# Will this change to a Trainium2 kernel pass its check?

The kernel runs 3 model parts in a row (ditl, santa, persimmon) on the 8 cores of one Trainium2 chip. It is written with Tile and Bass and kept as a source tree under src/, which a build step joins into one file. The check builds it, runs it in the instruction-level simulator with the race detector on, and compares the outputs with a reference. The source before the change passes.

## The change

~~~diff
--- a/src/common/attend.py
+++ /dev/null
@@ -1,65 +0,0 @@
-from src.common.types import ACT, AX, BF16, MAX
-TURNED = slice(448, 512)
-class Unit:
-    def __init__(self, scores, turn, shift, keys, weigh, norm, after=None):
-        self.scores, self.turn, self.shift, self.keys, self.weigh, self.norm, self.after = scores, turn, shift, keys, weigh, norm, after
-class Pipeline:
-    def __init__(self, env, s, scale):
-        self.env, self.nc, self.s, self.scale = env, env.nc, s, scale
-        self.read, self.freed = [0, 0], [0, 0]
-        self.pairs = self.tiles = self.copied = 0
-    def out(self, k):
-        return self.env.arena.bank(6 + k % 2)
-    def score(self, unit, i):
-        nc, s, p = self.nc, self.s, self.pairs % 2
-        self.pairs += 1
-        nc.tensor.wait_ge(s.dve.sem, self.read[p])
-        last, src, dst = unit.scores[i](self.env.arena.bank(2 * p, 2))
-        nc.vector.wait_ge(s.pe.sem, s.pe.up(last))
-        self.read[p] = self.maxed = s.dve.up(nc.vector.tensor_reduce(out=dst, in_=src, axis=AX, op=MAX, negate=True))
-    def turn(self, unit, k):
-        nc, s, t = self.nc, self.s, self.out(k)[:, TURNED].bitcast(BF16)
-        nc.tensor.wait_ge(s.dve.sem, self.maxed)
-        nc.tensor.wait_ge(s.act.sem, self.copied)
-        nc.vector.wait_ge(s.pe.sem, s.pe.up(unit.turn(t)))
-        self.ready = s.dve.up(unit.shift(t))
-    def run(self, units):
-        nc, s = self.nc, self.s
-        for i in range(len(units[0].scores)):
-            self.score(units[0], i)
-        self.turn(units[0], 0)
-        late = None
-        for k, unit in enumerate(units):
-            after, n = units[k + 1] if k + 1 < len(units) else None, len(unit.keys)
-            tiles = list(range(len(after.scores))) if after else []
-            for i in tiles[:2]:
-                self.score(after, i)
-            at = dict(zip((min(1, n - 1), min(3, n - 1)), tiles[2:]))
-            nc.tensor.wait_ge(s.dve.sem, self.ready)
-            exps = []
-            for j in range(n):
-                b = self.tiles % 2
-                self.tiles += 1
-                nc.tensor.wait_ge(s.act.sem, self.freed[b])
-                last, src, dst = unit.keys[j](self.env.arena.bank(4 + b))
-                nc.scalar.wait_ge(s.pe.sem, s.pe.up(last))
-                self.freed[b] = s.act.up(nc.scalar.activation(dst, src, ACT.Exp, scale=self.scale))
-                exps.append(self.freed[b])
-                if j in at:
-                    self.score(after, at.pop(j))
-                if j == 1 and late:
-                    late()
-                    late, self.copied = None, s.act.n
-                if j:
-                    nc.tensor.wait_ge(s.act.sem, exps[j - 1])
-                    unit.weigh(j - 1, self.out(k))
-            nc.tensor.wait_ge(s.act.sem, exps[-1])
-            nc.vector.wait_ge(s.pe.sem, s.pe.up(unit.weigh(n - 1, self.out(k))))
-            unit.norm(s, self.out(k))
-            if unit.after:
-                late = lambda unit=unit, bank=self.out(k), n=s.dve.n: unit.after(s, bank, n)
-            if after:
-                self.turn(after, k + 1)
-        if late:
-            late()
-
--- a/src/ditl/attention.py
+++ b/src/ditl/attention.py
@@ -1,4 +1,4 @@
-from src.common.attend import Pipeline, Unit
+from src.ditl.pipeline import Pipeline, Unit
 from src.common.section import section
 from src.common.types import AX, BF16, MUL
 from src.ditl import config as cfg
--- /dev/null
+++ b/src/ditl/pipeline.py
@@ -0,0 +1,65 @@
+from src.common.types import ACT, AX, BF16, MAX
+TURNED = slice(448, 512)
+class Unit:
+    def __init__(self, scores, turn, shift, keys, weigh, norm, after=None):
+        self.scores, self.turn, self.shift, self.keys, self.weigh, self.norm, self.after = scores, turn, shift, keys, weigh, norm, after
+class Pipeline:
+    def __init__(self, env, s, scale):
+        self.env, self.nc, self.s, self.scale = env, env.nc, s, scale
+        self.read, self.freed = [0, 0], [0, 0]
+        self.pairs = self.tiles = self.copied = 0
+    def out(self, k):
+        return self.env.arena.bank(6 + k % 2)
+    def score(self, unit, i):
+        nc, s, p = self.nc, self.s, self.pairs % 2
+        self.pairs += 1
+        nc.tensor.wait_ge(s.dve.sem, self.read[p])
+        last, src, dst = unit.scores[i](self.env.arena.bank(2 * p, 2))
+        nc.vector.wait_ge(s.pe.sem, s.pe.up(last))
+        self.read[p] = self.maxed = s.dve.up(nc.vector.tensor_reduce(out=dst, in_=src, axis=AX, op=MAX, negate=True))
+    def turn(self, unit, k):
+        nc, s, t = self.nc, self.s, self.out(k)[:, TURNED].bitcast(BF16)
+        nc.tensor.wait_ge(s.dve.sem, self.maxed)
+        nc.tensor.wait_ge(s.act.sem, self.copied)
+        nc.vector.wait_ge(s.pe.sem, s.pe.up(unit.turn(t)))
+        self.ready = s.dve.up(unit.shift(t))
+    def run(self, units):
+        nc, s = self.nc, self.s
+        for i in range(len(units[0].scores)):
+            self.score(units[0], i)
+        self.turn(units[0], 0)
+        late = None
+        for k, unit in enumerate(units):
+            after, n = units[k + 1] if k + 1 < len(units) else None, len(unit.keys)
+            tiles = list(range(len(after.scores))) if after else []
+            for i in tiles[:2]:
+                self.score(after, i)
+            at = dict(zip((min(1, n - 1), min(3, n - 1)), tiles[2:]))
+            nc.tensor.wait_ge(s.dve.sem, self.ready)
+            exps = []
+            for j in range(n):
+                b = self.tiles % 2
+                self.tiles += 1
+                nc.tensor.wait_ge(s.act.sem, self.freed[b])
+                last, src, dst = unit.keys[j](self.env.arena.bank(4 + b))
+                nc.scalar.wait_ge(s.pe.sem, s.pe.up(last))
+                self.freed[b] = s.act.up(nc.scalar.activation(dst, src, ACT.Exp, scale=self.scale))
+                exps.append(self.freed[b])
+                if j in at:
+                    self.score(after, at.pop(j))
+                if j == 1 and late:
+                    late()
+                    late, self.copied = None, s.act.n
+                if j:
+                    nc.tensor.wait_ge(s.act.sem, exps[j - 1])
+                    unit.weigh(j - 1, self.out(k))
+            nc.tensor.wait_ge(s.act.sem, exps[-1])
+            nc.vector.wait_ge(s.pe.sem, s.pe.up(unit.weigh(n - 1, self.out(k))))
+            unit.norm(s, self.out(k))
+            if unit.after:
+                late = lambda unit=unit, bank=self.out(k), n=s.dve.n: unit.after(s, bank, n)
+            if after:
+                self.turn(after, k + 1)
+        if late:
+            late()
+
--- a/src/santa/attention.py
+++ b/src/santa/attention.py
@@ -1,64 +1,69 @@
-from src.common.attend import Pipeline, Unit
 from src.common.section import section
-from src.common.types import BF16, MUL
-from src.santa import config as cfg
-def prepare(env, m):
-    env.nc.gpsimd.memset(m.mw[:], 0.0)
-    env.nc.gpsimd.memset(m.mb[:], 0.0)
-    env.nc.gpsimd.memset(m.v[:], 1.0)
-def unit(env, m, index, g, h):
-    nc, c = env.nc, env.consts
-    def score(i):
-        t = 3 * g + i
-        def f(pair):
-            q, n = m.q[:, h, t * 128 : (t + 1) * 128], (t + 1) * 128
-            for lo in range(0, n, 512):
-                hi, bank = min(lo + 512, n), pair[:, lo // 512, :]
-                diagonal = lo <= t * 128
-                last = nc.tensor.matmul(bank[:, : hi - lo], q, m.kt[:, lo:hi], start=True, stop=t * 128 >= hi)
-                if t * 128 < hi and diagonal:
-                    last = nc.tensor.matmul(bank[:, t * 128 - lo : n - lo], c.ident[:], c.causal_t[:], start=False, stop=True)
-            return last, pair.rearrange("p b f -> p (b f)")[:, :n], m.mw[:, index, i : i + 1]
-        return f
-    def key(j):
-        lo = max(0, j - 3 * g) * 128
-        def f(bank):
-            nc.tensor.matmul(bank[:, lo:384], m.kt[:, j * 128 : (j + 1) * 128], m.q[:, h, g * 384 + lo : (g + 1) * 384], start=True, stop=False)
-            if j >= 3 * g:
-                nc.tensor.matmul(bank[:, lo : lo + 128], c.ident[:], c.causal[:], start=False, stop=False)
-            last = nc.tensor.matmul(bank[:, lo:384], c.ones[:], m.mb[:, index, lo:384], start=False, stop=True)
-            return last, bank[:, lo:384], m.pt[:, index % 2, j, lo:384]
-        return f
-    def turn(t):
-        return nc.tensor.transpose(t[0:4, :], m.mw[:, index, :], c.ident[:])
-    def shift(t):
-        out = m.mb[0:4, index, :].rearrange("p (b f) -> p b f", b=3)
-        return nc.vector.tensor_tensor(out=out, in0=t[0:4].unsqueeze(1).broadcast_to([4, 3, 128]), in1=c.blocks[0:4, 0:3], op=MUL)
-    def weigh(j, bank):
-        for i in range(max(0, j - 3 * g), 3):
-            last = nc.tensor.matmul(bank[:, 129 * i : 129 * i + 129], m.pt[:, index % 2, j, i * 128 : (i + 1) * 128], m.v[:, j, :],
-                                    start=j == 0 and i == 0, stop=j == 3 * g + i, skip_group_check=True)
-        return last
-    def norm(s, bank):
-        out, rec = bank[:, 0:387].rearrange("p (t f) -> p t f", t=3), m.rec[:, index, 0:3]
-        nc.vector.wait_ge(s.dve.sem, s.dve.up(nc.vector.reciprocal(rec, out[:, :, 128])))
-        s.dve.up(nc.vector.tensor_tensor(out=m.mixq[:, index % 2], in0=out[:, :, 0:128], in1=rec.unsqueeze(2).broadcast_to([128, 3, 128]), op=MUL))
-    def after(s, bank, n):
-        t, mix = bank.bitcast(BF16)[:, 0:384], (m.mix0, m.mix1)[g]
-        nc.tensor.wait_ge(s.dve.sem, n)
-        for i in range(3):
-            last = nc.tensor.transpose(t[:, i * 128 : (i + 1) * 128], m.mixq[:, index % 2, i, :], c.ident[:])
-        nc.scalar.wait_ge(s.pe.sem, s.pe.up(last))
-        s.act.up(nc.scalar.copy(mix[:, h, :], t))
-        if h:
-            s.free(s.act, mix)
-    return Unit([score(i) for i in range(3)], turn, shift, [key(j) for j in range(3 * g + 3)], weigh, norm, after)
+from src.common.types import ACT, AX, BF16, MAX
+ITEMS = [(t, h) for t in (5, 4, 3, 2, 1, 0) for h in (0, 1)]
+N = len(ITEMS)
+class Attention:
+    def __init__(self, env, m, s):
+        self.env, self.m, self.s, self.nc, self.c = env, m, s, env.nc, env.consts
+        zero = [0] * (N + 5)
+        self.maxed, self.weighed, self.turned, self.out, self.mixed, self.normed, self.back, self.last = (list(zero) for _ in range(8))
+    def scores(self, i):
+        nc, m, s, c, (t, h) = self.nc, self.m, self.s, self.c, ITEMS[i]
+        pair, n = self.env.arena.bank(2 * (i % 2), 2), (t + 1) * 128
+        q = m.q[:, h, t * 128 : (t + 1) * 128]
+        nc.tensor.wait_ge(s.act.sem, self.weighed[i - 2])
+        for lo in range(0, n, 512):
+            hi, bank = min(lo + 512, n), pair[:, lo // 512, :]
+            last = nc.tensor.matmul(bank[:, : hi - lo], q, m.kt[:, lo:hi], start=True, stop=hi < n)
+        last = nc.tensor.matmul(bank[:, n - 128 - lo : n - lo], c.ident[:], c.causal_t[:], start=False, stop=True)
+        nc.vector.wait_ge(s.pe.sem, s.pe.up(last))
+        flat = pair.rearrange("p b f -> p (b f)")[:, :n]
+        self.maxed[i] = s.dve.up(nc.vector.tensor_reduce(out=m.nm[:, i : i + 1], in_=flat, axis=AX, op=MAX, negate=True))
+        nc.scalar.wait_ge(s.dve.sem, self.maxed[i])
+        nc.scalar.wait_ge(s.pe.sem, self.turned[i - 3])
+        self.weighed[i] = s.act.up(nc.scalar.activation(m.p[:, i % 3, :n], flat, ACT.Exp, bias=m.nm[:, i : i + 1], accum_out=m.sums[:, i : i + 1]))
+    def turn(self, i):
+        nc, m, s, c, n = self.nc, self.m, self.s, self.c, (ITEMS[i][0] + 1) * 128
+        bank = self.env.arena.bank(4 + i % 2).bitcast(BF16)
+        nc.tensor.wait_ge(s.act.sem, self.weighed[i])
+        nc.tensor.wait_ge(s.dve.sem, self.out[i - 2])
+        for j in range(0, n, 128):
+            last = nc.tensor.transpose(bank[:, j : j + 128], m.p[:, i % 3, j : j + 128], c.ident[:])
+        self.turned[i] = s.pe.up(last)
+        nc.vector.wait_ge(s.act.sem, self.weighed[i])
+        s.dve.up(nc.vector.reciprocal(m.rec[:, i : i + 1], m.sums[:, i : i + 1]))
+        nc.vector.wait_ge(s.pe.sem, self.turned[i])
+        self.out[i] = s.dve.up(nc.vector.tensor_copy(m.pt[:, i % 2, :n], bank[:, :n]))
+    def mix(self, i):
+        nc, m, s, t = self.nc, self.m, self.s, ITEMS[i][0]
+        bank = self.env.arena.bank(6 + i % 2)[:, 0:128]
+        nc.tensor.wait_ge(s.dve.sem, max(self.out[i], self.last[i - 2]))
+        for j in range(t + 1):
+            last = nc.tensor.matmul(bank, m.pt[:, i % 2, j * 128 : (j + 1) * 128], m.v[:, j, :], start=j == 0, stop=j == t)
+        self.mixed[i] = s.pe.up(last)
+        nc.scalar.wait_ge(s.pe.sem, self.mixed[i])
+        nc.scalar.wait_ge(s.dve.sem, self.out[i])
+        self.normed[i] = s.act.up(nc.scalar.activation(m.mixq[:, i % 2, :], bank, ACT.Copy, scale=m.rec[:, i : i + 1]))
+    def finish(self, i):
+        nc, m, s, c, (t, h) = self.nc, self.m, self.s, self.c, ITEMS[i]
+        bank = self.env.arena.bank(6 + i % 2).bitcast(BF16)[:, 512:640]
+        nc.tensor.wait_ge(s.act.sem, self.normed[i])
+        self.back[i] = s.pe.up(nc.tensor.transpose(bank, m.mixq[:, i % 2, :], c.ident[:]))
+        nc.vector.wait_ge(s.pe.sem, self.back[i])
+        mix = (m.mix0, m.mix1)[t // 3]
+        self.last[i] = s.dve.up(nc.vector.tensor_copy(mix[:, h, (t % 3) * 128 : (t % 3 + 1) * 128], bank))
+        if i in (5, 11):
+            s.free(s.dve, mix)
 def run(env, m):
     c = env.consts
     with section(env, "b_attention") as s:
-        Pipeline(env, s, cfg.SCALE).run([unit(env, m, i, g, h) for i, (g, h) in enumerate(((1, 0), (1, 1), (0, 0), (0, 1)))])
+        a = Attention(env, m, s)
+        for i in range(N + 4):
+            for step, at in ((a.scores, i), (a.turn, i - 2), (a.mix, i - 3), (a.finish, i - 4)):
+                if 0 <= at < N:
+                    step(at)
         everything = env.arena.banks(*range(8))
-        s.free(s.pe, m.q, m.kt, m.v, m.pt, m.mw, m.mb, m.mixq, c.ident, c.ones, c.causal, c.causal_t, *everything)
-        s.free(s.dve, m.mw, m.mb, m.rec, m.mixq, c.blocks, *everything)
-        s.free(s.act, m.pt, *everything)
+        s.free(s.pe, m.q, m.kt, m.v, m.p, m.pt, m.mixq, c.ident, c.causal_t, *everything)
+        s.free(s.dve, m.nm, m.sums, m.rec, m.pt, *everything)
+        s.free(s.act, m.p, m.nm, m.sums, m.rec, m.mixq, *everything)
 
--- a/src/santa/fold.py
+++ b/src/santa/fold.py
@@ -1,6 +1,7 @@
 from src.common import columns
 from src.common.section import section
 from src.common.types import ADD, MUL
+from src.santa import config as cfg
 def load(env, m):
     nc = env.nc
     for i, name in enumerate(("santa_g_a", "santa_b_a")):
@@ -35,4 +36,5 @@
         s.free(s.pe, wkv, wq, m.ga, *env.arena.banks(6))
 def bias_out(env, m):
     env.nc.vector.tensor_tensor(out=m.bias[:], in0=env.arena.bank(6)[:, 0:4], in1=m.cols[:, 0:4], op=ADD)
+    env.nc.vector.tensor_scalar_mul(m.bias[:, 0:2], m.bias[:, 0:2], cfg.SCALE)
 
--- a/src/santa/layer.py
+++ b/src/santa/layer.py
@@ -24,7 +24,6 @@
         qkv.keys_values(env, m)
         exchange.gather(cc, 2, m.kvs[:], m.kv[:], "R p k t -> S p R k t")
         exchange.gather(cc, 1, m.xs0[:], m.xt[:, 0], "R p k i -> S p R k i")
-        attention.prepare(env, m)
         env.stream.hold()
         weights.out(env, range(4, 8))
         weights.up(env)
--- a/src/santa/plan.py
+++ b/src/santa/plan.py
@@ -20,13 +20,14 @@
     "q": ([128, 2, 768], BF16, A + 28 * KB),
     "kt": ([128, 768], BF16, A + 31 * KB),
     "vt": ([128, 768], BF16, A + 32 * KB + 512),
-    "v": ([128, 6, 129], BF16, A + 34 * KB),
+    "v": ([128, 6, 128], BF16, A + 34 * KB),
     "mixes": ([128, 8, 2, 128], BF16, A + 36 * KB),
-    "mb": ([128, 4, 384], BF16, A + 55 * KB + 512),
-    "mw": ([128, 4, 4], BF16, A + 54 * KB),
-    "rec": ([128, 4, 4], F32, A + 54 * KB + 32),
-    "pt": ([128, 2, 6, 384], BF16, A + 44 * KB),
-    "mixq": ([128, 2, 3, 128], BF16, A + 61 * KB),
+    "p": ([128, 3, 768], BF16, A + 44 * KB),
+    "pt": ([128, 2, 768], BF16, A + 49 * KB),
+    "mixq": ([128, 2, 128], BF16, A + 52 * KB),
+    "nm": ([128, 12], F32, A + 52 * KB + 512),
+    "sums": ([128, 12], F32, A + 52 * KB + 576),
+    "rec": ([128, 12], F32, A + 52 * KB + 640),
     "mix0": ([128, 2, 384], BF16, A + 64 * KB),
     "mix1": ([128, 2, 384], BF16, A + 65 * KB + 512),
     "x1": ([128, 2048], F32, A + 12 * KB),
--- a/src/santa/qkv.py
+++ b/src/santa/qkv.py
@@ -1,6 +1,7 @@
 from src.common.groups import Groups
 from src.common.section import section
 from src.common.types import ACT, BF16
+from src.santa import config as cfg
 def keys_values(env, m):
     nc, a = env.nc, env.arena
     with section(env, "b_kv", 1) as s:
@@ -30,7 +31,7 @@
                         last = nc.tensor.matmul(bank[:, 0:384], m.wf[:, k, h * 128 : (h + 1) * 128], xs[:, :, k, :], start=k == 0, stop=k == 7)
                     return last
                 out, bias = m.q[:, h, g * 384 : (g + 1) * 384], m.bias[:, h : h + 1]
-                groups.run(matmuls, (nc.scalar, s.act, lambda bank: [nc.scalar.activation(out, bank[:, 0:384], ACT.Identity, bias=bias)]))
+                groups.run(matmuls, (nc.scalar, s.act, lambda bank: [nc.scalar.activation(out, bank[:, 0:384], ACT.Identity, bias=bias, scale=cfg.SCALE)]))
             s.free(s.pe, xs)
         s.free(s.pe, m.wf, *a.banks(4, 5, 6, 7))
         s.free(s.act, m.q, m.bias, *a.banks(4, 5, 6, 7))
@@ -48,7 +49,7 @@
         for t in range(6):
             last = nc.tensor.transpose(ps[:, t * 128 : (t + 1) * 128], m.vt[:, t * 128 : (t + 1) * 128], c.ident[:])
         nc.vector.wait_ge(s.pe.sem, s.pe.up(last))
-        s.dve.up(nc.vector.tensor_copy(m.v[:, :, 0:128], ps[:, 0:768].rearrange("p (t f) -> p t f", t=6)))
+        s.dve.up(nc.vector.tensor_copy(m.v[:], ps[:, 0:768].rearrange("p (t f) -> p t f", t=6)))
         s.free(s.pe, m.vt, c.ident, *a.banks(0))
         s.free(s.dve, m.vt, m.v, *a.banks(0))
 
~~~

## Review

The diff's hunk in src/santa/plan.py resizes v in place, moves and resizes pt, mixq and rec, and adds p, nm and sums. From that hunk: which other tiles of the plan have bytes between A + 34 KB and A + 66 KB, and what is the value of A?

~~~text
$ cat -n src/santa/plan.py | sed -n '1,60p'
1	from src.common.types import BF16, F32, KB
2	A = 4 * KB
3	T = A + 196 * KB
4	TABLE = {
5	    "wf": ([128, 8, 512], BF16, A + 44 * KB),
6	    "ga": ([128, 2, 2, 8], BF16, A + 58 * KB + 512),
7	    "ga32": ([128, 2, 2, 8], F32, A + 58 * KB + 576),
8	    "fold": ([128, 2, 256], F32, A + 59 * KB),
9	    "rows": ([44, 128], BF16, A + 96 * KB),
10	    "cols": ([128, 44], F32, T + 6688),
11	    "bias": ([128, 4], F32, T + 6880),
12	    "work": ([128, 64], F32, A + 8 * KB),
13	    "brow": ([128, 1024], BF16, A + 67 * KB),
14	    "xn": ([128, 1024], BF16, A + 6 * KB),
15	    "xt": ([128, 2, 8, 48], BF16, A + 40 * KB),
16	    "xs0": ([128, 8, 8, 48], BF16, A + 12 * KB),
17	    "xs1": ([128, 8, 8, 48], BF16, A + 18 * KB),
18	    "kv": ([128, 2, 96], BF16, A + 42 * KB),
19	    "kvs": ([128, 8, 2, 96], BF16, A + 24 * KB),
20	    "q": ([128, 2, 768], BF16, A + 28 * KB),
21	    "kt": ([128, 768], BF16, A + 31 * KB),
22	    "vt": ([128, 768], BF16, A + 32 * KB + 512),
23	    "v": ([128, 6, 129], BF16, A + 34 * KB),
24	    "mixes": ([128, 8, 2, 128], BF16, A + 36 * KB),
25	    "mb": ([128, 4, 384], BF16, A + 55 * KB + 512),
26	    "mw": ([128, 4, 4], BF16, A + 54 * KB),
27	    "rec": ([128, 4, 4], F32, A + 54 * KB + 32),
28	    "pt": ([128, 2, 6, 384], BF16, A + 44 * KB),
29	    "mixq": ([128, 2, 3, 128], BF16, A + 61 * KB),
30	    "mix0": ([128, 2, 384], BF16, A + 64 * KB),
31	    "mix1": ([128, 2, 384], BF16, A + 65 * KB + 512),
32	    "x1": ([128, 2048], F32, A + 12 * KB),
33	    "xn2": ([128, 2048], BF16, A + 20 * KB),
34	    "h2": ([128, 2, 16, 48], BF16, A + 24 * KB),
35	    "h2s1": ([128, 8, 16, 48], BF16, A + 40 * KB),
36	    "h2s0": ([128, 8, 16, 48], BF16, A + 52 * KB),
37	    "hid0": ([128, 8, 384], BF16, A + 28 * KB),
38	    "hid1": ([128, 8, 384], BF16, A + 34 * KB),
39	    "part0": ([128, 3, 512], BF16, A + 20 * KB),
40	    "part1": ([128, 3, 512], BF16, A + 23 * KB),
41	    **{f"z{i}": ([128, 3, 512], BF16, A + (64 + 3 * i) * KB) for i in range(4)},
42	    "y": ([128, 2048], BF16, A + 4 * KB),
43	}
~~~

The plan gives A as 4 KB and shows wf from A + 44 KB, h2s1 from A + 40 KB and h2s0 from A + 52 KB in the same range as the new p, pt, mixq, nm, sums and rec. The diff's hunk in src/santa/layer.py drops attention.prepare; in what order do the sections run there?

~~~text
$ cat -n src/santa/layer.py | sed -n '1,60p'
1	from src.common import exchange, warm
2	from src.common.types import ALL
3	from src.ditl import layer as ditl
4	from src.persimmon import layer as persimmon
5	from src.persimmon import weights as persimmon_weights
6	from src.santa import attention, ffn, fold, ln, out, plan, qkv, weights
7	def load(env):
8	    env.santa = env.arena.table("b", plan.TABLE)
9	    env.pack_b = fold.load(env, env.santa)
10	    env.nc.gpsimd.memset(env.santa.mixes[:], 0.0)
11	def early(env):
12	    nc, m = env.nc, env.santa
13	    env.pack_b.turn(nc, env.arena.bank(3), env.consts.ident)
14	    fold.bias(env, m)
15	    weights.out(env, range(4))
16	def attention_half(env):
17	    tc, m, x = env.tc, env.santa, env.ditl.y
18	    warm.up(env, 6, 7)
19	    ln.first(env, m, x)
20	    env.pack_b.out(env.nc, m.cols[:], "b_q", "b_m")
21	    fold.bias_out(env, m)
22	    with tc.collective(replica_groups=ALL, shared_outs=[m.xs0[:], m.xs1[:], m.kvs[:], m.mixes[:]], sems=4) as cc:
23	        exchange.gather(cc, 0, m.xs1[:], m.xt[:, 1], "R p k i -> S p R k i")
24	        qkv.keys_values(env, m)
25	        exchange.gather(cc, 2, m.kvs[:], m.kv[:], "R p k t -> S p R k t")
26	        exchange.gather(cc, 1, m.xs0[:], m.xt[:, 0], "R p k i -> S p R k i")
27	        attention.prepare(env, m)
28	        env.stream.hold()
29	        weights.out(env, range(4, 8))
30	        weights.up(env)
31	        out.load(env, m)
32	        persimmon.load(env)
33	        env.stream.hold()
34	        persimmon_weights.keys(env)
35	        warm.up(env, 12, 3)
36	        qkv.queries(env, m)
37	        qkv.order(env, m)
38	        attention.run(env, m)
39	        for g, mix in ((1, m.mix1), (0, m.mix0)):
40	            exchange.scatter(cc, 3, m.mixes[:, :, :, 64 * g : 64 * g + 48], mix[:], "R p h (S i) -> S p R h i", wait=g == 0, acquire=m.mixes[:])
41	    warm.up(env, 8, 3)
42	    at = {name: env.pack_b.at[name][0] for name in env.pack_b.at}
43	    with tc.collective(replica_groups=ALL, shared_outs=[env.y0_all[:, :, :], m.h2s0[:], m.h2s1[:]], sems=3) as cc:
44	        ditl.finish(env, cc, 2)
45	        out.run(env, m, x, (at["g_m"], at["b_m"]))
46	        exchange.gather(cc, 0, m.h2s1[:], m.h2[:, 1], "R p k i -> S p R k i")
47	        exchange.gather(cc, 1, m.h2s0[:], m.h2[:, 0], "R p k i -> S p R k i")
48	    env.b_up = at["b_up"]
49	    out.add_bias(env, m)
50	    for j in range(3):
51	        persimmon.turn_keys(env, j)
52	    warm.up(env, 6, 7)
53	def send(env, cc, slot, nb):
54	    m = env.santa
55	    exchange.scatter(cc, slot, getattr(m, f"z{nb}")[:], (m.part0, m.part1)[nb % 2][:], "R (S i) t f -> S (R i) t f", i=16)
56	def add_up(env, cc, slot, g, nb, which):
57	    m, cols = env.santa, slice(nb * 512, (nb + 1) * 512)
58	    ffn.add_up(env, m, g, nb, which, env.persimmon.work if g else None)
59	    exchange.gather(cc, slot, env.y1[g][nb], m.y[64 * g : 64 * g + 48, cols], "R p f -> S R p f")
60	def store(env, g, nb):
~~~

The order printed is ln.first, fold.bias_out, keys_values, queries, order, attention.run, scatters of mix1 then mix0, then ditl.finish and gathers into h2s1 and h2s0; these lines show no frees for wf or h2s. The diff's hunk in src/santa/qkv.py changes queries and order: what frees wf and m.v, and who writes kt, v and q before attention reads them?

~~~text
$ cat -n src/santa/qkv.py | sed -n '1,55p'
1	from src.common.groups import Groups
2	from src.common.section import section
3	from src.common.types import ACT, BF16
4	def keys_values(env, m):
5	    nc, a = env.nc, env.arena
6	    with section(env, "b_kv", 1) as s:
7	        for i in range(2):
8	            ps = a.bank(4 + i)[:, 0:96]
9	            for k in range(8):
10	                last = nc.tensor.matmul(ps, m.wf[:, k, 256 + 128 * i : 384 + 128 * i], m.xt[:, :, k, :], start=k == 0, stop=k == 7)
11	            n, bias = s.pe.up(last), m.bias[:, 2 + i : 3 + i]
12	            (nc.vector, nc.scalar)[i].wait_ge(s.pe.sem, n)
13	            if i == 0:
14	                s.dve.up(nc.vector.tensor_scalar_add(m.kv[:, i, :], ps, bias))
15	            else:
16	                s.act.up(nc.scalar.activation(m.kv[:, i, :], ps, ACT.Identity, bias=bias))
17	        s.free(s.pe, m.wf, m.xt, *a.banks(4, 5))
18	        s.free(s.dve, m.kv, m.bias, *a.banks(4))
19	        s.free(s.act, m.kv, m.bias, *a.banks(5))
20	def queries(env, m):
21	    nc, a = env.nc, env.arena
22	    with section(env, "b_q") as s:
23	        groups = Groups(env, s, (4, 5, 6, 7))
24	        for g, xs in ((1, m.xs1), (0, m.xs0)):
25	            for h in range(2):
26	                def matmuls(bank):
27	                    if g + h == 0:
28	                        env.stream.go(nc.tensor)
29	                    for k in range(8):
30	                        last = nc.tensor.matmul(bank[:, 0:384], m.wf[:, k, h * 128 : (h + 1) * 128], xs[:, :, k, :], start=k == 0, stop=k == 7)
31	                    return last
32	                out, bias = m.q[:, h, g * 384 : (g + 1) * 384], m.bias[:, h : h + 1]
33	                groups.run(matmuls, (nc.scalar, s.act, lambda bank: [nc.scalar.activation(out, bank[:, 0:384], ACT.Identity, bias=bias)]))
34	            s.free(s.pe, xs)
35	        s.free(s.pe, m.wf, *a.banks(4, 5, 6, 7))
36	        s.free(s.act, m.q, m.bias, *a.banks(4, 5, 6, 7))
37	def order(env, m):
38	    nc, a, c = env.nc, env.arena, env.consts
39	    ps = a.bank(0).bitcast(BF16)
40	    with section(env, "b_order", 1) as s:
41	        for g in range(2):
42	            for i, (dst, copy, up) in enumerate(((m.kt, nc.scalar.copy, s.act), (m.vt, nc.vector.tensor_copy, s.dve))):
43	                src = m.kvs[:, :, i, g * 48 : (g + 1) * 48]
44	                up.up(copy(dst[:, g * 384 : (g + 1) * 384].rearrange("p (r i) -> p r i", r=8), src))
45	        s.free(s.act, m.kt, m.kvs)
46	        s.free(s.dve, m.kvs)
47	        nc.tensor.wait_ge(s.dve.sem, s.dve.n)
48	        for t in range(6):
49	            last = nc.tensor.transpose(ps[:, t * 128 : (t + 1) * 128], m.vt[:, t * 128 : (t + 1) * 128], c.ident[:])
50	        nc.vector.wait_ge(s.pe.sem, s.pe.up(last))
51	        s.dve.up(nc.vector.tensor_copy(m.v[:, :, 0:128], ps[:, 0:768].rearrange("p (t f) -> p t f", t=6)))
52	        s.free(s.pe, m.vt, c.ident, *a.banks(0))
53	        s.free(s.dve, m.vt, m.v, *a.banks(0))
~~~

The order printed by src/santa/layer.py shows section-based steps that take tiles from the arena table created at its line 8. Tiles p and pt now start inside wf, mixq starts where wf ends, and the diff releases them with s.free: how does src/common/arena.py, the holder of env.arena, place tiles, banks and table entries?

~~~text
$ cat -n src/common/arena.py | sed -n '1,50p'
1	from src.common.types import F32, KB, P
2	SLAB = 207 * KB
3	BANK = 512
4	class Arena:
5	    def __init__(self, nc, stack):
6	        self.nc = nc
7	        self.base = -(-nc.sbuf_base // 32) * 32
8	        self.slab = stack.enter_context(nc.sbuf_tensor("slab", [P, SLAB // 4], F32))
9	        assert nc.sbuf_base == self.base + SLAB
10	        pairs = [nc.alloc_psum_tensor(f"pair{i}", [P, 2, BANK], F32) for i in range(2)]
11	        self.psum = [pairs[0], pairs[0], pairs[1], pairs[1], *(nc.alloc_psum_tensor(f"bank{i}", [P, 1, BANK], F32) for i in range(4, 8))]
12	    def place(self, name, shape, dtype, at):
13	        size = 4 if dtype == F32 else 2
14	        for d in shape[1:]:
15	            size *= d
16	        assert at % 32 == 0 and at + size <= SLAB, (name, at, size)
17	        return self.nc.alloc_sbuf_tensor_at(name, list(shape), dtype, offset=self.base + at)
18	    def table(self, layer, rows):
19	        out = Table()
20	        for name, (shape, dtype, at) in rows.items():
21	            setattr(out, name, self.place(f"{layer}_{name}", shape, dtype, at))
22	        return out
23	    def bank(self, i, n=1):
24	        return self.psum[i][:, :, :] if n == 2 else self.psum[i][:, i % 2 if i < 4 else 0, :]
25	    def banks(self, *which):
26	        return list({id(self.psum[i]): self.psum[i] for i in which}.values())
27	class Table:
28	    pass
~~~

The arena places table tiles at fixed offsets without a lifetime of its own, and banks 0-1 and 2-3 are pairs; queries frees wf on s.pe at line 35. From the section import in both qkv.py and the diff: in src/common/section.py, do s.pe, s.dve and s.act counts belong to one section?

~~~text
$ cat -n src/common/section.py | sed -n '1,70p'
1	from contextlib import contextmanager
2	ENGINES = ("pe", "act", "dve", "pool", "sp")
3	class Count:
4	    def __init__(self, sem):
5	        self.sem, self.n = sem, 0
6	    def up(self, inst, by=1):
7	        inst.then_inc(self.sem, by)
8	        self.n += by
9	        return self.n
10	class Section:
11	    def __init__(self, sems, done):
12	        self.done = done
13	        for name, sem in zip(ENGINES, sems):
14	            setattr(self, name, Count(sem))
15	    def free(self, count, *tensors, at=None):
16	        self.done.setdefault((count.sem, count.n if at is None else at), []).extend(t[:] for t in tensors)
17	@contextmanager
18	def section(env, name, which=0):
19	    done = {}
20	    s = Section(env.sems[which], done)
21	    with env.tc.tile_critical(name=name, done=done):
22	        yield s
23	        for e in ENGINES:
24	            c = getattr(s, e)
25	            if c.n:
26	                done.setdefault((c.sem, c.n), [])
~~~

section.py shows that each section takes env.sems[which] with its Count starting at zero and hands the frees to tile_critical as done, so b_q and b_attention share set 0; the lines do not show a reset or the wait for earlier users. Following that call from section.py: where in docs are done, aliasing bytes and the semaphore reset described?

~~~text
$ grep -rnE 'def tile_critical|done:|done=|accum_out|sem_clear|overlap|same.engine' docs
(library or docs, not printed)
~~~

The grep did not show tile_critical's code; it pointed to docs/trainium-docs/programming-models/02-tile.md lines 118 to 149 for done and to docs/trainium-docs/engines/02-vector-engine.md lines 325 to 341 for same-engine hazards and accum_out.

~~~text
$ cat -n docs/trainium-docs/programming-models/02-tile.md | sed -n '114,185p'
(library or docs, not printed)
~~~

The page says that for a section with done= Tile orders hand-placed aliases of different names and listed tiles at the edges, and that counts start at entry; inside the body accesses need their own waits. Following the deleted src/common/attend.py and the new global names in the diff: who else imports attend, reads m.bias, m.mw, m.mb or Santa's SCALE, or uses ACT.Copy or accum_out?

~~~text
$ grep -rnE 'attend\b|\.bias\b|santa\.(mw|mb|pt|v)\b|m\.(mw|mb)\b|SCALE|ACT\.Copy|accum_out|ACT = |src\.santa import attention|__name__|namespace|exec\(|ModuleType|import ast' src
src/ditl/config.py:3:SCALE = 0.125
src/ditl/config.py:6:C_SHIFT1, C_SCALE1, C_SHIFT2, C_SCALE2 = 0, 8, 24, 32
src/ditl/mod.py:39:        scale = m.cols[:, (cfg.C_SCALE1, cfg.C_SCALE2)[part] :][:, 0:8]
src/ditl/attention.py:1:from src.common.attend import Pipeline, Unit
src/ditl/attention.py:17:            return last, pair.rearrange("p b f -> p (b f)"), m.mw[:, index, free + i : free + i + 1]
src/ditl/attention.py:25:        return nc.tensor.transpose(t, m.mw[:, index, :], c.ident[:])
src/ditl/attention.py:54:        Pipeline(env, s, cfg.SCALE).run([unit(env, m, g, h) for g in range(2) for h in range(2)])
src/ditl/attention.py:55:        s.free(s.pe, m.q, m.k, m.v, m.pt, m.mw, m.mixq, c.ident, *env.arena.banks(*range(8)))
src/ditl/attention.py:56:        s.free(s.dve, m.q, m.mw, m.rec, m.mixq, c.blocks, *env.arena.banks(*range(8)))
src/ditl/qkv.py:11:    nc.vector.memset(m.mw[:], 0.0)
src/common/types.py:10:ACT = mybir.ActivationFunctionType
src/santa/config.py:3:SCALE = 0.088388348
src/santa/layer.py:6:from src.santa import attention, ffn, fold, ln, out, plan, qkv, weights
src/santa/layer.py:14:    fold.bias(env, m)
src/santa/fold.py:37:    env.nc.vector.tensor_tensor(out=m.bias[:], in0=env.arena.bank(6)[:, 0:4], in1=m.cols[:, 0:4], op=ADD)
src/santa/attention.py:1:from src.common.attend import Pipeline, Unit
src/santa/attention.py:6:    env.nc.gpsimd.memset(m.mw[:], 0.0)
src/santa/attention.py:7:    env.nc.gpsimd.memset(m.mb[:], 0.0)
src/santa/attention.py:21:            return last, pair.rearrange("p b f -> p (b f)")[:, :n], m.mw[:, index, i : i + 1]
src/santa/attention.py:29:            last = nc.tensor.matmul(bank[:, lo:384], c.ones[:], m.mb[:, index, lo:384], start=False, stop=True)
src/santa/attention.py:33:        return nc.tensor.transpose(t[0:4, :], m.mw[:, index, :], c.ident[:])
src/santa/attention.py:35:        out = m.mb[0:4, index, :].rearrange("p (b f) -> p b f", b=3)
src/santa/attention.py:59:        Pipeline(env, s, cfg.SCALE).run([unit(env, m, i, g, h) for i, (g, h) in enumerate(((1, 0), (1, 1), (0, 0), (0, 1)))])
src/santa/attention.py:61:        s.free(s.pe, m.q, m.kt, m.v, m.pt, m.mw, m.mb, m.mixq, c.ident, c.ones, c.causal, c.causal_t, *everything)
src/santa/attention.py:62:        s.free(s.dve, m.mw, m.mb, m.rec, m.mixq, c.blocks, *everything)
src/santa/qkv.py:11:            n, bias = s.pe.up(last), m.bias[:, 2 + i : 3 + i]
src/santa/qkv.py:18:        s.free(s.dve, m.kv, m.bias, *a.banks(4))
src/santa/qkv.py:19:        s.free(s.act, m.kv, m.bias, *a.banks(5))
src/santa/qkv.py:32:                out, bias = m.q[:, h, g * 384 : (g + 1) * 384], m.bias[:, h : h + 1]
src/santa/qkv.py:36:        s.free(s.act, m.q, m.bias, *a.banks(4, 5, 6, 7))
src/persimmon/proj.py:19:                s.dve.up(nc.vector.tensor_tensor(out=dst, in0=src, in1=m.bias[:, first : first + rows].rearrange("p i f -> p (i f)"), op=ADD))
src/persimmon/proj.py:21:        s.free(s.dve, m.qkv, m.bias, *a.banks(2))
src/persimmon/config.py:3:SCALE = 0.125
src/persimmon/prepare.py:7:        nc.sync.dma_start(out=m.bias[:, i, :], in_=broadcast(ins[f"persimmon_b_{n}"], 256, 48))
src/persimmon/softmax.py:17:        n = s.act.up(nc.scalar.activation(m.p9[:], m.e9[:], ACT.Exp, scale=cfg.SCALE))
src/build.py:8:import ast
src/build.py:205:if __name__ == "__main__":
~~~

Only src/ditl/attention.py and src/santa/attention.py import attend, the complete list under src/, so the move leaves no importer behind; accum_out and ACT.Copy had no use in src/ before; the joining in build.py is not shown. Following the earlier pointer to 02-vector-engine.md lines 325 to 341: what does the page say of same-engine accesses and accum_out?

~~~text
$ cat -n docs/trainium-docs/engines/02-vector-engine.md | sed -n '318,378p'
(library or docs, not printed)
~~~

The page reports, from trn2 under the default relaxed ordering, two patterns in which a VectorE op read stale what the op just before it had written, that a semaphore, another DVE op in between or the strict-ordering setting each cured this, and that a Vector call with accum_out runs as two instructions; it does not say which one carries the increment. From the diff's activation in scores: what do lib/concourse's lines say of activation's accum_out?

~~~text
$ grep -rnE 'accum_out.*(ACT|act|Activation|read|inc|zero)|ReadAccum|read_accum|acc_flags|AccumulatorRead|(ActivationFunctionType|ACT|AF)\.Copy\b|func (==|in|is).*Copy' lib/concourse
(library or docs, not printed)
~~~

The lines of lib/concourse showed neither which instruction carries the increment nor Copy with a scale; they pointed to numerics/act.py:160 for the sum. An earlier grep pointed to 03-scalar-engine.md line 17 for activation's signature. Following accum_out and ACT.Copy in the diff: what does the page docs/trainium-docs/engines/03-scalar-engine.md say of accum_out and scale operands?

~~~text
$ grep -rnE 'accum|Copy\b|scale' docs/trainium-docs/engines/03-scalar-engine.md
(library or docs, not printed)
~~~

The page gives func(scale * in + bias) with [128,1] tiles allowed, so Copy with a column scale is not excluded; it did not show the zeroing or carrier of accum_out, which stays open. Following build.py, met in the import grep: does joining into one file let Attention, N, ITEMS, cfg and the new src.ditl.pipeline collide or go missing?

~~~text
$ cat -n src/build.py | sed -n '1,80p'
1	"""Joins the modules under src/ into the graded kernel file: python src/build.py [output file].
2	
3	The modules import each other as usual, by full path: "from src.common.arena import place", "from src.common import arena".
4	The walk starts at src/main.py. In the joined file each module's top-level names get the module's path as a prefix, so two
5	modules may use the same name. Not supported: "import *", imports of src modules inside a function, look-ups of a
6	module's names by string (globals(), getattr on a module), assignments to another module's names.
7	"""
8	import ast
9	import json
10	import sys
11	from pathlib import Path
12	
13	SRC = Path(__file__).resolve().parent
14	NAME = (SRC / "NAME").read_text().strip()
15	FUNCS = (ast.FunctionDef, ast.AsyncFunctionDef, ast.Lambda)
16	COMPS = (ast.ListComp, ast.SetComp, ast.DictComp, ast.GeneratorExp)
17	
18	
19	def path_of(module):
20	    return SRC.parent / (module.replace(".", "/") + ".py")
21	
22	
23	def bound(nodes):
24	    """Names that these statements bind in their own scope."""
25	    out, todo = set(), list(nodes)
26	    while todo:
27	        n = todo.pop()
28	        if isinstance(n, (ast.FunctionDef, ast.AsyncFunctionDef, ast.ClassDef)):
29	            out.add(n.name)
30	        elif isinstance(n, (ast.Import, ast.ImportFrom)):
31	            out |= {(a.asname or a.name).split(".")[0] for a in n.names}
32	        elif isinstance(n, COMPS):
33	            todo += [x for x in ast.walk(n) if isinstance(x, ast.NamedExpr)]
34	        elif not isinstance(n, ast.Lambda):
35	            if isinstance(n, ast.Name) and not isinstance(n.ctx, ast.Load):
36	                out.add(n.id)
37	            if isinstance(n, (ast.ExceptHandler, ast.MatchAs, ast.MatchStar)) and n.name:
38	                out.add(n.name)
39	            todo += ast.iter_child_nodes(n)
40	    return out
41	
42	
43	class Module:
44	    def __init__(self, name):
45	        self.name, self.text = name, path_of(name).read_text()
46	        self.tree = ast.parse(self.text, str(path_of(name)))
47	        self.prefix = "" if name == "src.main" else name.removeprefix("src.").replace(".", "_") + "__"
48	        self.names, self.modules, self.drop, self.edits, self.strong, self.futures = {}, {}, [], [], set(), []
49	        for n in ast.walk(self.tree):
50	            ours = isinstance(n, ast.ImportFrom) and (n.level or (n.module or "").split(".")[0] == "src")
51	            ours = ours or isinstance(n, ast.Import) and any(a.name.split(".")[0] == "src" for a in n.names)
52	            if ours and (n not in self.tree.body or getattr(n, "level", 0)):
53	                sys.exit(f"{path_of(name)}:{n.lineno}: import src modules at the top of the file, by full path")
54	            if ours:
55	                self.drop.append(n)
56	                for a in n.names:
57	                    if isinstance(n, ast.Import):
58	                        if not a.asname:
59	                            sys.exit(f"{path_of(name)}:{n.lineno}: write 'import {a.name} as x'")
60	                        self.modules[a.asname] = a.name
61	                    elif path_of(f"{n.module}.{a.name}").exists():
62	                        self.modules[a.asname or a.name] = f"{n.module}.{a.name}"
63	                    else:
64	                        self.names[a.asname or a.name] = (n.module, a.name, n.lineno)
65	            elif isinstance(n, ast.ImportFrom) and n.module == "__future__":
66	                self.drop.append(n)
67	        self.own = bound(n for n in self.tree.body if n not in self.drop)
68	        self.imports = list(dict.fromkeys([m for m, _, _ in self.names.values()] + list(self.modules.values())))
69	
70	    def resolve(self, name, at):
71	        if name in self.own:
72	            return self.name, self.prefix + name
73	        if name not in self.names:
74	            sys.exit(f"{at}: {self.name} has no name {name}")
75	        module, there, line = self.names[name]
76	        return load(module).resolve(there, f"{path_of(self.name)}:{line}")
77	
78	    def edit(self, line, col, old, new):
79	        if new != old:
80	            self.edits.append((line, col, old, new))
~~~

build.py prefixes the top-level names of the modules other than src.main, as its docstring and line 47 show, so Attention, N and ITEMS do not collide, and src.ditl.pipeline resolves by path. Zeroing and increment carrier of accum_out are weighed as open. Does the changed kernel pass the check?

## Verdict

1. Santa's attention becomes a software pipeline of 12 items, with SCALE moved into q and its bias; ditl keeps the identical Pipeline.
2. Build: grep shows attend imported in the two changed files only; build.py lines 3-6 and 47 prefix names.
3. Memory, relative to A: p 44-48.5 KB, pt 49-52 KB, mixq 52-52.5 KB, then nm, sums, rec. p and pt overlap wf and later h2s1; the others overlap later h2s0. Tile orders those aliases at section edges (02-tile.md 153-154); qkv.py line 35 frees wf, and the diff lists the new tiles.
4. Banks and buffers previously followed Pipeline waits. Now scores waits weighed[i-2], turn waits out[i-2], mix waits last[i-2]. p waits turned[i-3]. pt reuse rests on turned[i], issued after mix(i-2); mixq reuse on mixed[i], issued after finish(i-2). Each follows from the step order in run.
5. Deadlock: every wait names a count of an earlier-issued instruction; negative indices hit zeros in the 17-entry lists. section.py and 02-tile.md 147-157 restart counts at entry, so set 0's sharing is harmless.
6. The reciprocal precedes out[i] on DVE, and ACT waits out[i] before reading rec. The in-place bias scale lies outside a section, where Tile adds the wait (02-vector-engine.md 325).
7. Weightiest risk: accum_out's zeroing and whether the increment covers the write of the sum. It stays open; the increment likely covers sums. Likely outcome: passes.

Forecast: passes.

## The check

~~~text
tile_stack_ditl_santa_persimmon.py: 50 modules, 1657 lines
Relative error of output 0 in the simulator: 2.339e-03
Relative error of output 1 in the simulator: 4.617e-03
Relative error of output 2 in the simulator: 4.890e-03
1 passed
~~~

## What the pass rests on

The result answered that the changed kernel passes, with three relative errors below 0.005; it did not show which wait mattered. The diff's step order puts scores(2) ahead of turn(0) in the third pass of run, so the wait on weighed[i - 2] alone guards this first reuse of bank pair 0. Does the check report a race without it?

In scores, the wait on weighed[i - 2] keeps TensorE from overwriting bank pair i % 2 before VectorE's maximum and ScalarE's Exp have read item i - 2. For i = 2 no earlier TensorE instruction in the section waits for either reader: scores(0) and scores(1) wait for zero, and turn(0) comes after scores(2). Without the wait, the matmuls of item 2 can write pair 0 while item 0 is being read. The tensor stays the same, so the race detector should report RaceCondition on that PSUM pair.

~~~diff
--- a/src/santa/attention.py
+++ b/src/santa/attention.py
@@ -11,7 +11,6 @@
         nc, m, s, c, (t, h) = self.nc, self.m, self.s, self.c, ITEMS[i]
         pair, n = self.env.arena.bank(2 * (i % 2), 2), (t + 1) * 128
         q = m.q[:, h, t * 128 : (t + 1) * 128]
-        nc.tensor.wait_ge(s.act.sem, self.weighed[i - 2])
         for lo in range(0, n, 512):
             hi, bank = min(lo + 512, n), pair[:, lo // 512, :]
             last = nc.tensor.matmul(bank[:, : hi - lo], q, m.kt[:, lo:hi], start=True, stop=hi < n)
~~~

The build should succeed and the run should end in a data race: RaceCondition on the pair0 PSUM tensor, between a TensorE matmul of scores in src/santa/attention.py and the VectorE maximum or ScalarE Exp of item 0.

~~~text
tile_stack_ditl_santa_persimmon.py: 50 modules, 1656 lines
E   concourse.bass_interp.WorkerRaceCondition: Worker process crashed during simulation: 1 (exit code 1), 2 (exit code 1), 3 (exit code 1), 4 (exit code 1), 5 (exit code 1), 6 (exit code 1), 7 (exit code 1), 8 (exit code 1)
E   Worker 1 raised bass_rust.PsumBankConflict: PSUM bank conflict (core 0): DVE READ(pair0) and the earlier PE WRITE(pair0) both use PSUM bank 0, partitions 0-31, and nothing orders them: the earlier instruction is PE instruction #982 and engine DVE is only synchronized with PE instructions through #978. Two engines may not access one 2048-byte PSUM bank within the same 32-partition quadrant at the same time, reads included and whether or not their bytes overlap (here partitions 0-127 on PE and 0-127 on DVE): the bank is one single-ported RAM per partition and the hardware does not arbitrate. On trn2 the NEFF runs to completion and NRT reports TRAINIUM_NC_ERROR_TYPE_PSUM_COLLISION (NRT_EXEC_COMPLETED_WITH_ERR, code 1004), a colliding read can return corrupted data and a colliding Activation or DVE write is mostly dropped; measured for every pairing of a PE write, an Activation read or write and a DVE read or write in one block, clean across quadrants and across banks. Order the two with a semaphore wait, or put them on different banks. (neuron-cc's scheduler fences such pairs, in a 
E   Prior Instruction I-2144 :  PE Matmult out=[dt.float32@pair0_set:[[1024, 128], [1, 512]]] in=[dt.bfloat16@timed_kernel/b_kt_1253_set:[[768, 128], [1, 512]], dt.bfloat16@timed_kernel/b_q_1252_set+512:[[1536, 128], [1, 128]]] start_tensor_calc=True stop_tensor_calc=True tile_size=(128, 128) tile_position=(0, 0)  layer=timed_kernel
E   Current Instruction I-2132 : DVE TensorReduce wait:S[pe1]>=23 out=[dt.float32@timed_kernel/b_nm_1260_set:[[12, 128], [1, 1]]] in=[dt.float32@pair0_set:[[1024, 128], [1, 768]]] op=AluOpType.max axis=AxisListType.X negate=True  update:S[dve0]++1 layer=timed_kernel
E   Prior WRITE AP: PhysicalAccessPattern(ap=[[1024, 128], [1, 512]], offset=0, dtype=dt.float32, dynamic_ap_info=None, memref='pair0', memsetref='pair0_set', shape_register=None, bass_ap=None)
E   Current READ AP: PhysicalAccessPattern(ap=[[1024, 128], [1, 768]], offset=0, dtype=dt.float32, dynamic_ap_info=None, memref='pair0', memsetref='pair0_set', shape_register=None, bass_ap=None)
E   Prior Instruction Traceback:
E     File "test_sim_stack_ditl_santa_persimmon.py", line 1161, in test_tile_stack_ditl_santa_persimmon
E       _rtest()
E     File "test_sim_stack_ditl_santa_persimmon.py", line 867, in test_tile_stack_ditl_santa_persimmon
E       _ret = tile_stack_ditl_santa_persimmon_kernel(tc, ins, outs)
E     File "src/main.py:23, in tile_stack_ditl_santa_persimmon_kernel
E       schedule__run(env)
E     File "src/schedule.py:8, in schedule__run
E       santa_layer__attention_half(env)
E     File "src/santa/layer.py:37, in santa_layer__attention_half
E       santa_attention__run(env, m)
E     File "src/santa/attention.py:63, in santa_attention__run
E       step(at)
E     File "src/santa/attention.py:16, in scores
E       last = nc.tensor.matmul(bank[:, : hi - lo], q, m.kt[:, lo:hi], start=True, stop=hi < n)
E   Current Instruction Traceback:
E     File "test_sim_stack_ditl_santa_persimmon.py", line 1161, in test_tile_stack_ditl_santa_persimmon
E       _rtest()
E     File "test_sim_stack_ditl_santa_persimmon.py", line 867, in test_tile_stack_ditl_santa_persimmon
E       _ret = tile_stack_ditl_santa_persimmon_kernel(tc, ins, outs)
E     File "src/main.py:23, in tile_stack_ditl_santa_persimmon_kernel
E       schedule__run(env)
E     File "src/schedule.py:8, in schedule__run
E       santa_layer__attention_half(env)
E     File "src/santa/layer.py:37, in santa_layer__attention_half
E       santa_attention__run(env, m)
E     File "src/santa/attention.py:63, in santa_attention__run
E       step(at)
E     File "src/santa/attention.py:20, in scores
E       self.maxed[i] = s.dve.up(nc.vector.tensor_reduce(out=m.nm[:, i : i + 1], in_=flat, axis=common_types__AX, op=common_types__MAX, negate=True))
E   (The other workers' errors are in this exception's `raised`, and on stderr.)
1 failed
~~~

## Why

In src/santa/attention.py, scores puts items two apart on one PSUM pair, and TensorE waits on s.act.sem for weighed[i - 2] before rewriting it; the Exp behind that count had waited for maxed[i - 2]. With the wait removed, the run failed on pair0: a TensorE matmul of scores and the VectorE maximum of item 0 both used bank 0, and nothing ordered them. The runs do not isolate later reuses, the other waits, the aliasing of p and pt with wf, or accum_out.

The try slipped only in the error's name: RaceCondition was forecast, and worker 1 raised PsumBankConflict.

In these runs, reuse of a score pair held where TensorE waited for the pair's last reader, the maximum in the old Pipeline.score and the Exp in the new scores, and failed where the new scores lost that wait.

Read before the verdict: src/santa/plan.py:1-60, src/santa/layer.py:1-60, src/santa/qkv.py:1-55, src/common/arena.py:1-50, src/common/section.py:1-70, docs/trainium-docs/programming-models/02-tile.md:114-185, docs/trainium-docs/engines/02-vector-engine.md:318-378, src/build.py:1-80.
